# Will this change to a Trainium2 kernel pass its check?

The kernel runs 3 model parts in a row (unet, mamba780, pythia1b) on the 8 cores of one Trainium2 chip. It is written with Tile and Bass and kept as a source tree under src/, which a build step joins into one file. The check builds it, runs it in the instruction-level simulator with the race detector on, and compares the outputs with a reference. The source before the change passes.

## The change

~~~diff
--- a/src/common/consts.py
+++ b/src/common/consts.py
@@ -44,5 +44,7 @@
     v.tensor_reduce(m["sel4"], m["identf"].rearrange("p (g k) -> p k g", g=4), AX.X, ALU.add).then_inc(s.dve)
     v.wait_ge(s.dve, n.dve + 10)
     v.tensor_copy(m["sel4b"], m["sel4"]).then_inc(s.dve)
-    return n._replace(dve=n.dve + 11, pool=n.pool + 11)
+    v.wait_ge(s.pool, n.pool + 10)
+    v.tensor_copy(m["trib"], m["tri"]).then_inc(s.dve)
+    return n._replace(dve=n.dve + 12, pool=n.pool + 11)
 
--- a/src/common/kit.py
+++ b/src/common/kit.py
@@ -17,9 +17,9 @@
         self.pe, self.act, self.dve, self.pool = (tc.alloc_semaphore(f"{n}_at") for n in ("pe", "act", "dve", "pool"))
         self.par = [tc.alloc_semaphore(f"par{i}") for i in range(5)]
         self.ring = [tc.alloc_semaphore(f"ring{i}") for i in range(RING)]
-        self.sent, self.gone = (tc.alloc_semaphore(n) for n in ("sent", "gone"))
+        self.sent, self.gone, self.settled = (tc.alloc_semaphore(n) for n in ("sent", "gone", "settled"))
         self.recv = [tc.alloc_semaphore(f"recv{i}", fresh=True) for i in range(LANES)]
-        self.credit = [tc.alloc_semaphore(f"credit{i}", fresh=True) for i in range(3)]
+        self.credit = [tc.alloc_semaphore(f"credit{i}", fresh=True) for i in range(4)]
 def whole(tensor):
     return tensor[tuple(slice(None) for _ in tensor.shape)]
 class Kit:
--- a/src/mamba/block.py
+++ b/src/mamba/block.py
@@ -1,22 +1,23 @@
 from src.common import exchange
 from src.mamba import handover, out, prenorm, proj, ssd
-def run(kit, n):
-    m, s, g = kit.m, kit.s, kit.nc.gpsimd
+def project(kit, n):
     xg_at = n.dve + 2
     n = prenorm.run(kit, n)
-    n = proj.run(kit, n, xg_at)
+    return proj.run(kit, n, xg_at)
+def scan(kit, n):
+    m, s, g = kit.m, kit.s, kit.nc.gpsimd
     n = ssd.states(kit, n)
     n = ssd.chunk(kit, n, 0, n.pool)
     n = ssd.values(kit, n, 0)
+    first = n.pool
     n = handover.block(kit, n, 2, (1, 2))
-    n = ssd.chunk(kit, n, 1, n.pool - 2)
+    n = ssd.chunk(kit, n, 1, first)
+    n = out.run(kit, n, 2, 7)
     n = ssd.values(kit, n, 1)
-    for b, banks in ((0, (6, 7)), (1, (3, 4)), (3, (6, 7))):
-        n = handover.block(kit, n, b, banks)
-    g.wait_ge(s.pe, n.pe)
-    exchange.grant(kit, 2, [m["Z2"], m["Z0"], m["Z1"]])
-    n = out.run(kit, n, 2, 0)
-    n = ssd.chunk(kit, n, 2, n.pool - 3)
-    n = out.run(kit, n, 0, 1)
-    return out.run(kit, n, 1, 2)
+    for b in (0, 1, 3):
+        n = handover.block(kit, n, b, (1, 2))
+    g.wait_ge(s.act, n.act)
+    exchange.grant(kit, 3, [m["Z0"], m["Z1"]])
+    exchange.grant(kit, 0, [m["GP"]])
+    return n
 
--- a/src/mamba/config.py
+++ b/src/mamba/config.py
@@ -11,5 +11,5 @@
 }
 GA, GO, TV, TP = 0, 12, 15, 27
 ORDER = (2, 0, 1)
-PG, Z, DT, U, WO, END = 33, 39, 45, 51, 57, 58
+PG, Z, DT, U, WO, END = 34, 40, 46, 52, 58, 59
 
--- a/src/mamba/handover.py
+++ b/src/mamba/handover.py
@@ -2,6 +2,7 @@
 from src.mamba.config import COLS
 def block(kit, n, b, banks):
     nc, m, s = kit.nc, kit.m, kit.s
+    a, g = nc.scalar, nc.gpsimd
     y = m["y0n"][:, b, 0:1280].rearrange("p (r x) -> p r x", x=160)
     nc.tensor.wait_ge(s.act, n.act)
     nc.tensor.wait_ge(s.dve, n.dve)
@@ -13,21 +14,20 @@
             mm = nc.tensor.transpose(out, m["G0"][:, 5 * half + k, 128 * b : 128 * b + 128], m["identb"])
         mm.then_inc(s.pe)
     first, second = (kit.psb(i)[:, 0:640].rearrange("p (t k) -> p t k", k=128) for i in banks)
-    nc.scalar.wait_ge(s.pe, n.pe + 1)
-    nc.scalar.copy(y[:, 0:5, 0:128], first).then_inc(s.act)
-    nc.vector.wait_ge(s.pe, n.pe + 2)
-    nc.vector.tensor_copy(y[:, 5:8, 0:128], second[:, 0:3]).then_inc(s.dve)
-    for a in range(2):
-        nc.vector.tensor_copy(y[:, :, 128 + 16 * a : 144 + 16 * a], second[:, 3 + a].rearrange("p (r k) -> p r k", r=8)).then_inc(s.dve)
-    g = nc.gpsimd
-    g.wait_ge(s.act, n.act + 1)
-    g.wait_ge(s.dve, n.dve + 3)
+    a.wait_ge(s.pe, n.pe + 1)
+    a.copy(y[:, 0:5, 0:128], first).then_inc(s.act)
+    a.wait_ge(s.pe, n.pe + 2)
+    a.copy(y[:, 5:8, 0:128], second[:, 0:3]).then_inc(s.act)
+    for i in range(2):
+        a.copy(y[:, :, 128 + 16 * i : 144 + 16 * i], second[:, 3 + i].rearrange("p (r k) -> p r k", r=8)).then_inc(s.act)
+    n = n._replace(pe=n.pe + 2, act=n.act + 4)
     if b == 3:
-        return n._replace(pe=n.pe + 2, act=n.act + 1, dve=n.dve + 3)
+        return n
+    g.wait_ge(s.act, n.act)
     g.tensor_copy(m["y0n"][:, b, 1280:1536], m["y0n"][:, b, 0:256]).then_inc(s.pool)
     g.wait_ge(s.pool, n.pool + 1)
     g.tensor_copy(m["xres"][:, b], m["y0n"][:, b, bass.ds(kit.core["gpsimd"] * COLS, COLS)]).then_inc(s.pool)
-    return n._replace(pe=n.pe + 2, act=n.act + 1, dve=n.dve + 3, pool=n.pool + 2)
+    return n._replace(pool=n.pool + 2)
 def store(kit):
     out = kit.outs[0].rearrange("(b p) c -> p b c", p=128)
     kit.nc.sync.dma_start(out=out, in_=kit.m["y0n"][:, :, 0:1280])
--- a/src/mamba/out.py
+++ b/src/mamba/out.py
@@ -27,7 +27,7 @@
     v.wait_ge(s.pool, n.pool + 1)
     v.wait_ge(s.pe, n.pe + 1)
     v.scalar_tensor_tensor(m["yo"][:, b], ps, r[:, 1:2], m["xres"][:, b], ALU.mult, ALU.add).then_inc(s.dve)
-    g.wait_ge(s.credit[2], 32)
+    g.wait_ge(*((s.credit[2], 32) if b == 2 else (s.credit[3], 16)))
     g.wait_ge(s.dve, n.dve + 3)
     exchange.send(kit, ZLANE[b], m[f"Z{b}"], m["yo"][:, b])
     return n._replace(pe=n.pe + 1, dve=n.dve + 3, pool=n.pool + 1, sent=n.sent + 16)
--- a/src/mamba/plan.py
+++ b/src/mamba/plan.py
@@ -1,59 +1,62 @@
-from src.common.arena import BF16, F32, M_OUT, M_PRE, M_PROJ, M_SSD, P_LN, U_AT, U_IN, U_O
+from src.common.arena import BF16, F32, M_OUT, M_PRE, M_PROJ, M_SSD, P_AT, P_END, U_IN, U_O
 D = 168064
 S = 5120
 V = 69824
+C = 209312
 ROWS = [
     ("mz", 51200, (128, 12, 392), BF16, U_IN, M_PROJ),
     ("mu", 60608, (128, 12, 384), BF16, U_IN, M_PROJ),
     ("mpg", V, (128, 12, 256), BF16, U_IN, M_PROJ),
     ("mwo", 76928, (128, 24, 192), BF16, U_IN, M_OUT),
     ("G0", 30720, (128, 10, 512), BF16, U_O, M_SSD),
-    ("y0n", D, (128, 4, 1536), BF16, M_SSD, M_OUT),
+    ("y0n", D, (128, 4, 1536), BF16, M_SSD, P_END),
     ("xg", D + 12288, (128, 12, 384), BF16, M_PRE, M_PROJ),
     ("up", D + 21504, (128, 5, 388), BF16, M_PROJ, M_PROJ),
-    ("uS", D + 25408, (128, 5, 384), BF16, M_PROJ, M_SSD),
-    ("sz", D + 29248, (128, 3, 384), BF16, M_PROJ, M_SSD),
+    ("uS", D + 25408, (128, 5, 384), BF16, M_PROJ, P_AT),
+    ("sz", D + 29248, (128, 3, 384), BF16, M_PROJ, P_AT),
     ("rbc", D + 31552, (128, 384), F32, M_PRE, M_PROJ),
-    ("t1", D + 33088, (128, 384), F32, M_SSD, M_SSD),
-    ("yb", D + 34624, (128, 384), BF16, M_SSD, M_SSD),
+    ("t1", D + 33088, (128, 384), F32, M_SSD, P_AT),
+    ("yb", D + 34624, (128, 384), BF16, M_SSD, P_AT),
     ("sqb", 40960, (128, 10, 384), BF16, M_PRE, M_PRE),
     ("dup", D, (128, 384), BF16, M_PRE, M_PRE),
     ("dg", 0, (128, 20, 128), BF16, M_PRE, M_PROJ),
     ("mrows", 50560, (128, 128), BF16, U_IN, M_PRE),
-    ("pm", S, (128, 36), F32, M_PRE, M_SSD),
+    ("pm", S, (128, 36), F32, M_PRE, P_AT),
     ("rst", S + 160, (128, 3), F32, M_PRE, M_PROJ),
-    ("mrs", S + 192, (128, 3, 2), F32, M_OUT, M_OUT),
+    ("mrs", S + 192, (128, 3, 2), F32, M_OUT, P_AT),
     ("dtb", 50816, (128, 6), BF16, U_IN, M_PROJ),
     ("alog", 50848, (128, 6), BF16, U_IN, M_PROJ),
-    ("skp", 50880, (128, 6), BF16, U_IN, M_SSD),
+    ("skp", 50880, (128, 6), BF16, U_IN, P_AT),
     ("aneg", S + 320, (128, 6), F32, M_PRE, M_PROJ),
     ("wts", S + 352, (128, 10), BF16, M_PRE, M_PRE),
     ("dx", S + 384, (128, 3, 6), F32, M_PROJ, M_PROJ),
     ("dl", S + 480, (128, 3, 6), F32, M_PROJ, M_PROJ),
-    ("dt", S + 576, (128, 3, 6), F32, M_PROJ, M_SSD),
+    ("dt", S + 576, (128, 3, 6), F32, M_PROJ, P_AT),
     ("dA", S + 672, (128, 3, 6), F32, M_PROJ, M_SSD),
     ("lr", S + 768, (128, 3, 6), F32, M_PROJ, M_SSD),
-    ("nlr", S + 864, (128, 3, 6), F32, M_PROJ, M_SSD),
-    ("elr", S + 960, (128, 3, 6), F32, M_PROJ, M_SSD),
+    ("nlr", S + 864, (128, 3, 6), F32, M_PROJ, P_AT),
+    ("elr", S + 960, (128, 3, 6), F32, M_PROJ, P_AT),
     ("dte", S + 1056, (128, 3, 6), F32, M_PROJ, M_SSD),
-    ("ec", S + 1152, (128, 3, 6), F32, M_PROJ, M_SSD),
-    ("vT", S + 1312, (128, 3, 384), BF16, M_PROJ, M_SSD),
-    ("vdt", S + 3616, (128, 3, 384), BF16, M_PROJ, M_SSD),
-    ("vs", S + 5920, (128, 3, 384), BF16, M_PROJ, M_SSD),
-    ("fd", S + 8224, (128, 6, 128), BF16, M_PROJ, M_SSD),
-    ("lk", 47136, (128, 2, 6, 128), BF16, M_PROJ, M_SSD),
+    ("ec", S + 1152, (128, 3, 6), F32, M_PROJ, P_AT),
+    ("dAb", C, (128, 2, 18), BF16, M_PROJ, P_AT),
+    ("trib", C + 96, (128, 128), BF16, U_IN, P_AT),
+    ("vT", S + 1312, (128, 3, 384), BF16, M_PROJ, P_AT),
+    ("vdt", S + 3616, (128, 3, 384), BF16, M_PROJ, P_AT),
+    ("vs", S + 5920, (128, 3, 384), BF16, M_PROJ, P_AT),
+    ("fd", S + 8224, (128, 6, 128), BF16, M_PROJ, P_AT),
+    ("lk", 47136, (128, 2, 6, 128), BF16, M_PROJ, P_AT),
     ("vde", V, (128, 2, 384), BF16, M_SSD, M_SSD),
     ("pn", V + 1536, (128, 2, 128), BF16, M_SSD, M_SSD),
-    ("gT", V + 2048, (128, 3, 128), BF16, M_SSD, M_SSD),
-    ("H", V + 2816, (128, 2, 384), BF16, M_SSD, M_SSD),
-    ("ys", V + 4352, (128, 3, 400), BF16, M_SSD, M_SSD),
+    ("gT", V + 2048, (128, 3, 128), BF16, M_SSD, P_AT),
+    ("H", V + 2816, (128, 2, 384), BF16, M_SSD, P_AT),
+    ("ys", V + 4352, (128, 3, 400), BF16, M_SSD, P_AT),
     ("Y2", 40960, (128, 8, 386), BF16, M_PROJ, M_OUT),
-    ("Y0", D + 12288, (128, 8, 386), BF16, M_SSD, M_OUT),
-    ("Y1", 60608, (128, 8, 386), BF16, M_SSD, M_OUT),
-    ("xres", 66784, (128, 3, 192), BF16, M_SSD, M_OUT),
-    ("yo", 67936, (128, 3, 192), BF16, M_SSD, M_OUT),
-    ("Z2", 27648, (128, 8, 192), BF16, M_OUT, P_LN),
-    ("Z0", 30720, (128, 8, 192), BF16, M_OUT, P_LN),
-    ("Z1", 0, (128, 8, 192), BF16, M_OUT, P_LN),
+    ("Y0", D + 12288, (128, 8, 386), BF16, M_SSD, P_AT),
+    ("Y1", D + 18464, (128, 8, 386), BF16, M_SSD, P_AT),
+    ("xres", C + 352, (128, 3, 192), BF16, M_SSD, P_AT),
+    ("yo", C + 1504, (128, 3, 192), BF16, M_SSD, P_AT),
+    ("Z2", 27648, (128, 8, 192), BF16, M_OUT, P_END),
+    ("Z0", 30720, (128, 8, 192), BF16, M_OUT, P_END),
+    ("Z1", 0, (128, 8, 192), BF16, M_OUT, P_END),
 ]
 
--- a/src/mamba/proj.py
+++ b/src/mamba/proj.py
@@ -2,7 +2,7 @@
 from src.common.kit import ACT, ALU
 from src.mamba import prenorm
 from src.mamba.config import DT, PG, U, Z
-PE_END, ACT_END, DVE_END, POOL_END = 22, 26, 29, 3
+PE_END, ACT_END, DVE_END, POOL_END = 22, 26, 32, 3
 Z_PE, Z_ACT, Z_DVE = {2: 4, 0: 6, 1: 8}, {2: 3, 0: 5, 1: 6}, {2: 2, 0: 4, 1: 5}
 Z_BANK = {2: 2, 0: 3, 1: 4}
 def weights(kit, first):
@@ -35,7 +35,9 @@
     for i, bank in enumerate(banks):
         for h in range(3):
             ps = kit.ps[bank][:, 128 * h : 128 * h + 128]
-            nc.tensor.matmul(ps, m["dA"][:, b, 3 * i + h : 3 * i + h + 1].to_broadcast([128, 128]), m["tri"], start=True, stop=False)
+            for half in range(2):
+                col = 6 * b + 3 * i + h
+                nc.tensor.matmul(ps, m["dAb"][:, half, col : col + 1].to_broadcast([128, 128]), m["trib"], start=half == 0, stop=False)
             mm = nc.tensor.matmul(ps, m["identb"], m["fence"], start=False, stop=True)
         mm.then_inc(kit.s.pe)
 def run_pe(kit, n, xg_at):
@@ -65,22 +67,23 @@
         mm = pe.matmul(kit.ps[7][:, part], m["uS"][:, 3, part], m["uS"][:, 4, part], start=True, stop=True)
     mm.then_inc(s.pe)
     turn(kit, 5, 3, (0, 1))
+    tile(kit, 1, m["mu"], 128)
     dve(7)
     flat = m["dA"].rearrange("p b h -> p (b h)")
     pe.matmul(kit.ps[6][:, 0:18], m["tri"], flat, start=True, stop=True)
     pe.matmul(kit.ps[6][:, 32:50], m["onesf"][:, 0:1].to_broadcast([128, 128]), flat, start=True, stop=True).then_inc(s.pe)
-    tile(kit, 1, m["mu"], 128)
     dve(8)
     act(3)
     conv(kit, 2, 0)
     act(6)
+    dve(11)
     decays(kit, (3, 4), 2)
     tile(kit, 0, m["mu"], 256)
     dve(12)
     conv(kit, 1, 1)
     act(21)
     turn(kit, 2, 0, (0, 1, 2))
-    dve(20)
+    dve(23)
     act(11)
     conv(kit, 5, 2)
     act(22)
@@ -98,7 +101,7 @@
         dve(Z_DVE[b])
         a.activation(m["sz"][:, b], kit.ps[Z_BANK[b]][:, 0:384], ACT.Silu, scale=m["rst"][:, b : b + 1]).then_inc(s.act)
     def by_position(group, bank, k):
-        dve(23 + 3 * k)
+        dve(26 + 3 * k)
         a.copy(m["vT"][:, :, 128 * k : 128 * k + 128], kit.psb(bank)[:, 0:384].rearrange("p (b c) -> p b c", b=3)).then_inc(s.act)
     silu_conv(5, 5, 3)
     silu_gate(2)
@@ -116,7 +119,7 @@
     pe(11)
     a.copy(m["pn"].rearrange("p b c -> p (b c)"), kit.psb(5)[:, 0:256]).then_inc(s.act)
     flat = lambda name: m[name].rearrange("p b h -> p (b h)")
-    dve(11)
+    dve(15)
     a.activation(flat("ec"), kit.ps[6][:, 32:50], ACT.Exp).then_inc(s.act)
     a.activation(flat("elr"), flat("lr"), ACT.Exp).then_inc(s.act)
     a.activation(flat("dte"), flat("dte"), ACT.Exp).then_inc(s.act)
@@ -167,23 +170,30 @@
     v.tensor_tensor(m["dA"], m["dt"], m["aneg"].unsqueeze(1).to_broadcast([128, 3, 6]), ALU.mult).then_inc(s.dve)
     scaled(9, 0, 0)
     flat = lambda name: m[name].rearrange("p b h -> p (b h)")
-    pe(12)
+    v.wait_ge(s.dve, n.dve + 7)
+    v.tensor_copy(m["dAb"][:, 0], flat("dA")).then_inc(s.dve)
+    v.wait_ge(s.dve, n.dve + 9)
+    v.tensor_tensor(flat("dx"), flat("dA"), m["dAb"][:, 0], ALU.subtract).then_inc(s.dve)
+    v.wait_ge(s.dve, n.dve + 10)
+    v.tensor_copy(m["dAb"][:, 1], flat("dx")).then_inc(s.dve)
+    scaled(12, 1, 1)
+    pe(13)
     v.tensor_copy(flat("lr"), kit.ps[6][:, 0:18]).then_inc(s.dve)
     v.tensor_scalar_mul(flat("nlr"), kit.ps[6][:, 0:18], -1.0).then_inc(s.dve)
-    v.wait_ge(s.dve, n.dve + 9)
+    v.wait_ge(s.dve, n.dve + 13)
     v.tensor_tensor(flat("dte"), kit.ps[6][:, 32:50], flat("lr"), ALU.subtract).then_inc(s.dve)
-    scaled(13, 1, 1)
     act(14)
     v.tensor_tensor(m["dte"], m["dte"], m["dt"], ALU.mult).then_inc(s.dve)
     links(kit, 2, 0, n.act + 14)
     scaled(17, 0, 2)
-    v.wait_ge(s.dve, n.dve + 13)
+    v.wait_ge(s.dve, n.dve + 16)
     factors(0, 2, 19)
     factors(1, 1, 21)
     factors(2, 5, 22)
 def run_pool(kit, n):
-    kit.nc.gpsimd.wait_ge(kit.s.pe, n.pe + 17)
+    kit.nc.gpsimd.wait_ge(kit.s.pe, n.pe + 20)
     exchange.grant(kit, 1, [kit.m["Y2"], kit.m["Y0"], kit.m["Y1"]])
+    exchange.grant(kit, 2, [kit.m["Z2"]])
     for k in range(3):
         kit.nc.gpsimd.wait_ge(kit.s.act, n.act + (23, 25, 26)[k])
         skip(kit, 2, slice(128 * k, 128 * k + 128), 2 * k, 2)
--- a/src/pythia/block.py
+++ b/src/pythia/block.py
@@ -1,20 +1,26 @@
+from src.mamba import out, ssd
 from src.pythia import attn, ffn, final, norm
-def run(kit, n):
+def project(kit, n):
     ready = n.dve + 24
     n = norm.run(kit, n)
     n = attn.project(kit, n, ready)
-    qkv = n
-    n = ffn.up(kit, n, ready + 16)
+    return ffn.up(kit, n, ready + 16), n
+def attend(kit, n, qkv, values):
     up = n
     n = attn.combine(kit, n, qkv.act, qkv.dve)
-    n = attn.scores(kit, n, n.dve)
+    combined = n.dve
+    n = ssd.chunk(kit, n, 2, values)
+    n = attn.scores(kit, n, combined)
     n = attn.turn(kit, n)
     n = ffn.hidden(kit, n, up.act, up.dve)
     hid = n.act - 1
     n = attn.softmax(kit, n)
+    n = out.run(kit, n, 0, 0)
     ffn.down(kit, hid)
     n = attn.weighted(kit, n)
     n = attn.values(kit, n, n.dve)
-    n = ffn.attended(kit, n, n.dve)
+    mixed = n.dve
+    n = out.run(kit, n, 1, 0)
+    n = ffn.attended(kit, n, mixed)
     return final.run(kit, n)
 
--- a/src/pythia/config.py
+++ b/src/pythia/config.py
@@ -17,5 +17,5 @@
 }
 PARAMS = (("g_a", 16), ("b_a", 16), ("g_m", 16), ("b_m", 16), ("b_o", 16), ("b_down", 16), ("b_up", 8))
 GA, BA, GM, BM, BO, BD, BU = 0, 16, 32, 48, 64, 80, 96
-K, V, QKV, UP, OUT, DOWN, END = 32, 58, 59, 62, 66, 67, 70
+K, V, QKV, UP, OUT, DOWN, END = 32, 33, 59, 62, 66, 67, 71
 
--- a/src/pythia/ffn.py
+++ b/src/pythia/ffn.py
@@ -39,10 +39,10 @@
     return mm
 def down(kit, act):
     pe, m, s = kit.nc.tensor, kit.m, kit.s
-    for load in range(DOWN, DOWN + 3):
+    for load in range(DOWN, DOWN + 4):
         pe.wait_ge(s.ring[load % 8], 16 * (load // 8 + 1))
     pe.wait_ge(s.act, act)
-    rows = [m["pdA"][:, 0], m["pdA"][:, 1], m["pdB"][:, 0]] + [m["pdC"][:, k] for k in range(5)]
+    rows = [m[name][:, k] for name, count in (("pdA", 2), ("pdB", 1), ("pdC", 2), ("pdD", 3)) for k in range(count)]
     for k in range(8):
         product(kit, k, m["hid"][:, k], rows[k], k in (6, 7))
 def attended(kit, n, dve):
--- a/src/pythia/norm.py
+++ b/src/pythia/norm.py
@@ -36,6 +36,7 @@
     v.bn_aggr(st[:, 24:26], st[:, 0:24]).then_inc(s.dve)
     v.wait_ge(s.dve, n.dve + 5)
     v.tensor_scalar_add(st[:, 26:27], st[:, 25:26], EPS).then_inc(s.dve)
+    nc.gpsimd.wait_ge(s.pool, n.pool)
     nc.gpsimd.wait_ge(s.dve, n.dve + 6)
     nc.gpsimd.tensor_tensor(st[:, 27:28], st[:, 26:27], m["mhalf"][R], ALU.pow).then_inc(s.pool)
     rows = kit.ps[4][:, 0:64].rearrange("p (i k) -> p i k", i=2)
--- a/src/pythia/plan.py
+++ b/src/pythia/plan.py
@@ -10,33 +10,34 @@
     ("pwo", 86144, (128, 2, 2048), BF16, M_SSD, P_FF),
     ("pdB", 94336, (128, 1, 2048), BF16, M_SSD, P_FF),
     ("pdA", 51200, (128, 2, 2048), BF16, M_SSD, P_FF),
-    ("pdC", 180352, (128, 5, 2048), BF16, P_LN, P_FF),
+    ("pdC", 60608, (128, 2, 2048), BF16, M_SSD, P_FF),
+    ("pdD", 110720, (128, 3, 2048), BF16, P_AT, P_FF),
     ("prows", C, (128, 128), BF16, U_IN, P_LN),
     ("brow", C + 256, (1, 768), BF16, U_IN, P_QKV),
     ("cs", C + 1792, (128, 2, 32), BF16, U_IN, P_QKV),
     ("pp", C + 1920, (128, 112), F32, U_O, P_END),
     ("xh", 3072, (128, 12, 32), F32, P_LN, P_LN),
-    ("xs", 4608, (128, 12, 32), BF16, P_LN, P_END),
-    ("hA", 5376, (128, 16, 32), BF16, P_LN, P_QKV),
-    ("hM", 6400, (128, 16, 32), BF16, P_LN, P_FF),
-    ("qT", 7424, (128, 2, 32), BF16, P_QKV, P_AT),
-    ("qkvT", 7552, (128, 6, 32), F32, P_QKV, P_AT),
-    ("sall", 8320, (32, 132), F32, P_QKV, P_AT),
-    ("pr", 8864, (32, 132), F32, P_AT, P_AT),
-    ("pTb", 9408, (128, 32), BF16, P_AT, P_AT),
-    ("mixT", 9472, (128, 2, 32), BF16, P_AT, P_FF),
-    ("sx", 9600, (32, 8), F32, P_AT, P_AT),
-    ("s32", 9632, (128, 32), F32, P_AT, P_AT),
-    ("prod", 9760, (128, 2, 32), F32, P_QKV, P_AT),
-    ("lst", 10016, (128, 32), F32, P_LN, P_LN),
-    ("dsb", 10144, (128, 2048), BF16, P_FF, P_FF),
-    ("qkvp", T, (128, 3, 256), BF16, P_QKV, P_QKV),
-    ("rt", T + 1536, (128, 4, 2, 32), F32, P_QKV, P_QKV),
-    ("upS", T + 2560, (128, 1024), BF16, P_FF, P_FF),
-    ("pre", T + 4608, (128, 8, 32), F32, P_FF, P_FF),
-    ("hid", T + 5632, (128, 8, 32), BF16, P_FF, P_FF),
-    ("part", T + 6144, (128, 16, 24), BF16, P_END, P_END),
-    ("fin", T + 6912, (128, 16, 24), BF16, P_END, P_END),
+    ("xs", 192704, (128, 12, 32), BF16, P_LN, P_END),
+    ("hA", 68800, (128, 16, 32), BF16, P_LN, P_QKV),
+    ("hM", 69824, (128, 16, 32), BF16, P_LN, P_FF),
+    ("lst", 211968, (128, 32), F32, P_LN, P_LN),
+    ("qkvp", 199616, (128, 3, 256), BF16, P_QKV, P_QKV),
+    ("rt", 59392, (128, 4, 2, 32), F32, P_QKV, P_QKV),
+    ("qT", 4608, (128, 2, 32), BF16, P_QKV, P_AT),
+    ("s32", 4736, (128, 32), F32, P_QKV, P_AT),
+    ("prod", 4864, (128, 2, 32), F32, P_QKV, P_AT),
+    ("qkvT", 39936, (128, 6, 32), F32, P_QKV, P_AT),
+    ("pTb", 40704, (128, 32), BF16, P_AT, P_AT),
+    ("mixT", 40768, (128, 2, 32), BF16, P_AT, P_FF),
+    ("sx", 40896, (32, 8), F32, P_AT, P_AT),
+    ("sall", 70848, (32, 132), F32, P_AT, P_AT),
+    ("pr", 68800, (32, 132), F32, P_AT, P_AT),
+    ("upS", T, (128, 1024), BF16, P_QKV, P_FF),
+    ("dsb", T + 2048, (128, 2048), BF16, P_FF, P_FF),
+    ("pre", 3072, (128, 8, 32), F32, P_AT, P_FF),
+    ("hid", 4096, (128, 8, 32), BF16, P_AT, P_FF),
+    ("part", 59392, (128, 16, 24), BF16, P_END, P_END),
+    ("fin", 3072, (128, 16, 24), BF16, P_END, P_END),
     ("orow", T, (24, 2048), BF16, P_END, P_END),
     ("bsum", C + 2368, (128, 16), F32, U_O, P_END),
     ("GP", 33792, (128, 8, 384), BF16, P_LN, P_END),
--- a/src/pythia/weights.py
+++ b/src/pythia/weights.py
@@ -12,7 +12,7 @@
 def rest(kit, name, at):
     m, ins = kit.m, kit.ins
     down = stream.rows(ins["pythia1b_w_down"])
-    src = {"pwo": stream.rows(ins["pythia1b_w_o"]), "pdA": down[:, 0:2], "pdB": down[:, 2:3], "pdC": down[:, 3:8]}
+    src = {"pwo": stream.rows(ins["pythia1b_w_o"]), "pdA": down[:, 0:2], "pdB": down[:, 2:3], "pdC": down[:, 3:5], "pdD": down[:, 5:8]}
     return stream.issue(kit, at, [(m[name], src[name])])
 PARAM_LOADS = len(PARAMS) + 5
 def parameters(kit):
--- a/src/schedule.py
+++ b/src/schedule.py
@@ -1,6 +1,6 @@
 from src.common import consts, exchange, pe, stream
 from src.common.kit import N
-from src.mamba import block, handover, out, prenorm
+from src.mamba import block, handover, out, prenorm, proj
 from src.mamba import plan as mamba_plan
 from src.mamba import weights as mamba_weights
 from src.pythia import block as pythia_block
@@ -10,6 +10,7 @@
 from src.pythia.config import END, K, OUT, V
 from src.unet import attn, conv, intake, output, weights
 from src.unet import plan as unet_plan
+GRANTS = 8
 ROWS = [*consts.ROWS, *unet_plan.ROWS, *mamba_plan.ROWS, *pythia_plan.ROWS]
 def early_loads(kit):
     recv = kit.s.recv
@@ -18,11 +19,11 @@
     mamba_weights.params(kit)
     stream.hold(kit, recv[2], 64)
     pythia_weights.cache(kit, "pK", K)
+    pythia_weights.cache(kit, "pV", V)
     pythia_weights.parameters(kit)
     stream.hold(kit, recv[2], 112)
     mamba_weights.run(kit)
     stream.hold(kit, recv[5], 48)
-    pythia_weights.cache(kit, "pV", V)
     pythia_weights.first(kit)
 def unet(kit, n):
     n = consts.build(kit, n)
@@ -34,31 +35,45 @@
     n = cache.turn(kit, n, range(3), (2, 6))
     n = output.run(kit, n)
     return cache.turn(kit, n, range(3, 6), (2, 6))
+def settle(kit, n):
+    g, s = kit.nc.gpsimd, kit.s
+    for lane, count in ((6, 64), (5, 64), (7, 16), (0, 128)):
+        g.wait_ge(s.recv[lane], count)
+    g.wait_ge(s.sent, n.sent)
+    g.wait_ge(s.gone, 16 * GRANTS)
+    for i in range(8):
+        g.wait_ge(s.ring[i], 16 * ((END - 1 - i) // 8 + 1))
+    g.sem_inc(s.settled, 1)
 def run(kit):
-    g, s = kit.nc.gpsimd, kit.s
-    with kit.tc.tile_critical(name="all"):
+    s, m, done = kit.s, kit.m, {}
+    with kit.tc.tile_critical(name="all", done=done):
         n = unet(kit, N())
         turned = n.pe
         n = norm.setup(kit, n, 4)
         n = prenorm.setup(kit, n)
         pe.warm(kit, 1, 20)
+        n = block.project(kit, n)
         stream.hold(kit, s.pe, turned)
         at = pythia_weights.rest(kit, "pwo", OUT)
         at = pythia_weights.rest(kit, "pdB", at)
-        n = block.run(kit, n)
-        exchange.grant(kit, 0, [kit.m["GP"]])
-        stream.hold(kit, s.pe, n.pe)
-        at = pythia_weights.rest(kit, "pdA", at)
-        pythia_weights.rest(kit, "pdC", at)
-        n = pythia_block.run(kit, n)
-        for lane, count in ((6, 64), (5, 64), (7, 16), (0, 128)):
-            g.wait_ge(s.recv[lane], count)
-        g.wait_ge(s.sent, n.sent)
-        g.wait_ge(s.gone, 112)
-        for i in range(8):
-            g.wait_ge(s.ring[i], 16 * ((END - 1 - i) // 8 + 1))
+        for name, group in (("pdA", 8), ("pdC", 17)):
+            stream.hold(kit, s.pe, n.pe - proj.PE_END + group)
+            at = pythia_weights.rest(kit, name, at)
+        n = block.scan(kit, n)
+        values = n.pool - 4
+        rows = n
+        n, qkv = pythia_block.project(kit, n)
+        stream.hold(kit, s.pe, qkv.pe)
+        pythia_weights.rest(kit, "pdD", at)
+        n = pythia_block.attend(kit, n, qkv, values)
+        settle(kit, n)
+        done[s.act, rows.act] = [m["y0n"]]
+        done[s.pool, rows.pool] = [m["y0n"]]
+        done[s.act, n.act] = done[s.dve, n.dve] = [m["orow"]]
+        done[s.pool, n.pool] = []
+        done[s.settled, 1] = [ap for name, ap in m.items() if name not in ("y0n", "orow")] + kit.ps
     handover.store(kit)
     for b in range(3):
         out.store(kit, b)
-    kit.nc.sync.dma_start(out=kit.outs[2], in_=kit.m["orow"])
+    kit.nc.sync.dma_start(out=kit.outs[2], in_=m["orow"])
 
--- a/src/unet/conv.py
+++ b/src/unet/conv.py
@@ -85,7 +85,7 @@
     n = groupnorm.moments(kit, n._replace(pe=n.pe + 4, act=n.act + 1, dve=at + 1), 0, 2)
     gain, shift = ((G2, B2), (G3, B3))[rnd - 1]
     n = groupnorm.affine(kit, n, m["pc"][:, gain], m["pc"][:, shift], m["aff"][:, rnd], banks[4], EPS, IDLE[rnd - 1])
-    pe_warm.warm(kit, IDLE[rnd - 1], 14)
+    pe_warm.warm(kit, IDLE[rnd - 1], 16)
     g.wait_ge(s.dve, n.dve)
     share.affine(kit, rnd)
     return n._replace(sent=n.sent + (144 if rnd == 2 else 96))
--- a/src/unet/intake.py
+++ b/src/unet/intake.py
@@ -11,25 +11,24 @@
         v.memset(ap, 0.0).then_inc(s.dve)
     nc.tensor.wait_ge(s.pool, consts.IDENT)
     nc.tensor.wait_ge(s.ring[X], 16)
-    for lo, hi, ps in ((0, 128, main), (128, 160, rem)):
+    for lo, hi, ps in ((128, 160, rem), (0, 128, main)):
         for b in range(4):
             mm = nc.tensor.transpose(ps[:, 128 * b : 128 * b + 128], m["xo"][:, b, lo:hi], m["identb"])
         mm.then_inc(s.pe)
-    for group, dst, ps in ((1, m["hs"][:, 0:512], main), (2, m["hr"], rem)):
+    for group, dst, ps in ((1, m["hr"], rem), (2, m["hs"][:, 0:512], main)):
         a.wait_ge(s.pe, n.pe + group)
         a.copy(dst, ps).then_inc(s.act)
     v.wait_ge(s.dve, n.dve + 1)
     v.wait_ge(s.act, n.act + 1)
+    v.bn_stats(m["bn"][0:32, 1, 0:6], m["hr"]).then_inc(s.dve)
+    v.wait_ge(s.act, n.act + 2)
     v.bn_stats(m["bn"][:, 0, 0:6], m["hs"][:, 0:512]).then_inc(s.dve)
-    v.wait_ge(s.act, n.act + 2)
-    v.bn_stats(m["bn"][0:32, 1, 0:6], m["hr"]).then_inc(s.dve)
-    for count, send in ((1, share.main), (2, share.rem)):
-        g.wait_ge(s.act, n.act + count)
-        for i in range(2):
-            send(kit, 0, i)
-    n = n._replace(pe=n.pe + 2, act=n.act + 2, dve=n.dve + 5, sent=n.sent + 64)
-    n = groupnorm.moments(kit, n, 0, 1)
-    return groupnorm.moments(kit, n, 1, 1)
+    g.wait_ge(s.act, n.act + 2)
+    share.rem(kit, 0, 0)
+    share.main(kit, 0, 0)
+    n = n._replace(pe=n.pe + 2, act=n.act + 2, dve=n.dve + 5, sent=n.sent + 32)
+    n = groupnorm.moments(kit, n, 1, 1)
+    return groupnorm.moments(kit, n, 0, 1)
 def parameters(kit, n):
     nc, m, s = kit.nc, kit.m, kit.s
     v, k = nc.vector, len(PARAMS)
@@ -64,9 +63,11 @@
     n = groupnorm.affine(kit, n, m["pc"][:, G1], m["pc"][:, B1], m["aff"][:, 0], kit.ps[7][:, 256:264], EPS, 1)
     g.wait_ge(s.dve, n.dve)
     share.affine(kit, 0)
+    share.rem(kit, 0, 1)
+    share.main(kit, 0, 1)
     kit.core["gpsimd"] = g.partition_id()
-    n = head_parameters(kit, n._replace(sent=n.sent + 32))
-    pe_warm.warm(kit, 1, 14)
+    n = head_parameters(kit, n._replace(sent=n.sent + 64))
+    pe_warm.warm(kit, 1, 20)
     n = share.normalize(kit, n, 0)
     n = share.silu(kit, n, 0)
     g.wait_ge(s.dve, n.dve)
--- a/src/unet/weights.py
+++ b/src/unet/weights.py
@@ -22,6 +22,8 @@
 def convs(kit):
     begin(kit)
     conv(kit, "c1", C1)
+    for lane in range(3):
+        stream.hold(kit, kit.s.recv[lane], 32)
     conv(kit, "c2", C2)
 def heads(kit, name, at):
     core, loads = kit.core["sync"], []
~~~

## Review

The diff moves ssd.chunk for i = 2 (block 1 by ORDER) behind the Pythia projections and changes its last argument from n.pool - 3 to values, and chunk 1 gets first. This look, from src/mamba/block.py in the diff, asks which waits, banks and tiles src/mamba/ssd.py uses in chunk and values.

~~~text
$ cat -n src/mamba/ssd.py | sed -n '1,80p'
1	from src.common import exchange
2	from src.common.arena import F32
3	from src.common.kit import ACT, ALU
4	from src.mamba import proj
5	from src.mamba.config import GO, ORDER
6	LANE = {2: 3, 0: 4, 1: 2}
7	INSIDE, BEFORE, DECAY, TURNED = (0, 5, 0), (3, None, 3), (None, (1, 2), (1, 2)), (4, 4, 6)
8	def wide(col):
9	    return col.unsqueeze(2).to_broadcast([128, 6, 64])
10	def heads(ap):
11	    return ap.rearrange("p (h e) -> p h e", h=6)
12	def states(kit, n):
13	    nc, m, s = kit.nc, kit.m, kit.s
14	    v = nc.vector
15	    nc.tensor.wait_ge(s.act, n.act)
16	    nc.tensor.wait_ge(s.dve, n.dve)
17	    for b in range(2):
18	        mm = nc.tensor.matmul(kit.ps[6 + b][:, 0:384], m["pn"][:, b], m["vde"][:, b], start=True, stop=True)
19	    mm.then_inc(s.pe)
20	    v.wait_ge(s.pe, n.pe + 1)
21	    v.tensor_tensor(heads(m["t1"]), heads(kit.ps[6][:, 0:384]), wide(m["ec"][:, 1]), ALU.mult).then_inc(s.dve)
22	    v.wait_ge(s.dve, n.dve + 1)
23	    v.tensor_tensor(m["H"][:, 1], m["t1"], kit.ps[7][:, 0:384], ALU.add).then_inc(s.dve)
24	    nc.scalar.wait_ge(s.dve, n.dve + 1)
25	    nc.scalar.copy(m["H"][:, 0], kit.ps[6][:, 0:384]).then_inc(s.act)
26	    return n._replace(pe=n.pe + 1, act=n.act + 1, dve=n.dve + 2)
27	def values(kit, n, b):
28	    g, m, s = kit.nc.gpsimd, kit.m, kit.s
29	    g.tensor_tensor(heads(m["vdt"][:, b]), heads(m["vT"][:, b]), wide(m["dt"][:, b]), ALU.mult).then_inc(s.pool)
30	    proj.skip(kit, b, slice(0, 384), 0, 6)
31	    return n._replace(pool=n.pool + 2)
32	def quadratic(kit, n, i, values_at, links_at):
33	    nc, m, s = kit.nc, kit.m, kit.s
34	    pe, b = nc.tensor, ORDER[i]
35	    inside = kit.ps[INSIDE[i]][:, 0:384]
36	    pe.wait_ge(s.pool, values_at)
37	    pe.wait_ge(s.dve, links_at)
38	    pe.matmul(inside, m["identb"], m["vs"][:, b], start=True, stop=False)
39	    for h in range(6):
40	        part = slice(64 * h, 64 * h + 64)
41	        mm = pe.matmul(inside[:, part], m["lk"][:, i % 2, h], m["vdt"][:, b, part], start=False, stop=h == 5)
42	    mm.then_inc(s.pe)
43	    if b:
44	        pe.matmul(kit.ps[BEFORE[i]][:, 0:384], m["uS"][:, 4, 128 * b : 128 * b + 128], m["H"][:, b - 1], start=True, stop=True).then_inc(s.pe)
45	def gated(kit, n, i, groups):
46	    v, m, s = kit.nc.vector, kit.m, kit.s
47	    b = ORDER[i]
48	    inside = kit.ps[INSIDE[i]][:, 0:384]
49	    v.wait_ge(s.pe, groups[-1])
50	    if b:
51	        v.tensor_tensor(heads(m["t1"]), heads(kit.ps[BEFORE[i]][:, 0:384]), wide(m["elr"][:, b]), ALU.mult).then_inc(s.dve)
52	        v.wait_ge(s.dve, n.dve + 1)
53	        v.tensor_tensor(m["t1"], m["t1"], inside, ALU.add).then_inc(s.dve)
54	        v.wait_ge(s.dve, n.dve + 2)
55	        v.tensor_tensor(m["yb"], m["t1"], m["sz"][:, b], ALU.mult).then_inc(s.dve)
56	    else:
57	        v.tensor_tensor(m["yb"], inside, m["sz"][:, b], ALU.mult).then_inc(s.dve)
58	    return n._replace(dve=n.dve + (3 if b else 1))
59	def chunk(kit, n, i, values_at):
60	    nc, m, s = kit.nc, kit.m, kit.s
61	    pe, v, g, b = nc.tensor, nc.vector, nc.gpsimd, ORDER[i]
62	    if i:
63	        pe.wait_ge(s.act, n.act)
64	        pe.wait_ge(s.dve, n.dve)
65	        proj.decays(kit, DECAY[i], b)
66	        kit.nc.scalar.wait_ge(s.dve, n.dve)
67	        proj.fades(kit, n, b, (1, 2), DECAY[i])
68	        proj.links(kit, b, i % 2, n.act)
69	        n = n._replace(pe=n.pe + 2, act=n.act + 6, dve=n.dve + 6)
70	    quadratic(kit, n, i, values_at, n.dve)
71	    groups = [n.pe + 1, n.pe + 2] if b else [n.pe + 1]
72	    n = gated(kit, n, i, groups)._replace(pe=groups[-1])
73	    ys = m["ys"][:, i]
74	    nc.scalar.wait_ge(s.dve, n.dve)
75	    nc.scalar.activation(m["t1"], m["yb"], ACT.Square, accum_out=ys[:, 384:386].bitcast(F32)).then_inc(s.act)
76	    pe.wait_ge(s.dve, n.dve)
77	    ps = kit.psb(TURNED[i])
78	    for k in range(3):
79	        mm = pe.transpose(ps[:, 128 * k : 128 * k + 128], m["yb"][:, 128 * k : 128 * k + 128], m["identb"])
80	    mm.then_inc(s.pe)
~~~

The lines showed chunk 1 decaying into banks 1 and 2 and summing in bank 5, and chunk 2 using banks 3 and 0, with turned rows in 4 and 6. Handover now uses banks 1 and 2, which fades receives. This look asks how ssd.chunk ends: its gpsimd waits, the credit it takes, its final counts.

~~~text
$ cat -n src/mamba/ssd.py | sed -n '80,110p'
80	    mm.then_inc(s.pe)
81	    v.wait_ge(s.pe, n.pe + 1)
82	    for k in range(3):
83	        part = slice(128 * k, 128 * k + 128)
84	        v.tensor_scalar_mul(ys[:, part], ps[:, part], m["pm"][:, GO + k : GO + k + 1]).then_inc(s.dve)
85	    g.wait_ge(s.credit[1], 32)
86	    g.wait_ge(s.act, n.act + 1)
87	    g.wait_ge(s.dve, n.dve + 3)
88	    exchange.send(kit, LANE[b], m[f"Y{b}"].bitcast(F32), ys[:, 0:386].bitcast(F32))
89	    return n._replace(pe=n.pe + 1, act=n.act + 1, dve=n.dve + 3, sent=n.sent + 16)
~~~

The closing lines showed gpsimd waiting for credit[1] at 32 before each Y send. The diff leaves credit[2] at 32 for block 2, adds credit[3] at 16, and raises gone to 16 times 8. This look, from exchange.grant in the diff, asks which semaphores one grant adds to.

~~~text
$ cat -n src/common/exchange.py | sed -n '1,70p'
1	def grant(kit, which, bufs):
2	    kit.nc.gpsimd.remote_sem_update_broadcast(kit.s.credit[which], kit.s.gone, release=bufs)
3	def broadcast(kit, lane, dst, src, pattern, **sizes):
4	    kit.nc.gpsimd.remote_dma_broadcast_einops(dst, src, remote_sem=kit.s.recv[lane], local_sem=kit.s.sent, repeat=pattern, sizes=sizes or None)
5	def send(kit, lane, dst, src):
6	    broadcast(kit, lane, dst, src, "R p c -> S p R c")
7	def send_rem(kit, lane, dst, src):
8	    for a in range(2):
9	        broadcast(kit, lane, dst[:, 8 + a], src[16 * a : 16 * a + 16], "R p c -> S (R p) c")
10	def send_woven(kit, lane, dst, src):
11	    broadcast(kit, lane, dst, src, "R (k t) c -> S (R k) t c", k=16)
~~~

exchange.grant is one remote update on credit[which] counted on gone, with the buffers as release; the amount is not in those lines. Thresholds 16 and 32 and GRANTS = 8 depend on how many grants each credit gets. This look asks where all grants and waits on credit, gone, recv and settled stand in src.

~~~text
$ grep -rnE 'grant\(|credit|s\.gone|settled|GRANTS|s\.recv\[|LANE *=|\.release|hold\(' src
src/mamba/proj.py:186:    exchange.grant(kit, 1, [kit.m["Y2"], kit.m["Y0"], kit.m["Y1"]])
src/mamba/handover.py:9:        nc.tensor.wait_ge(s.recv[6], 48)
src/mamba/block.py:17:    exchange.grant(kit, 2, [m["Z2"], m["Z0"], m["Z1"]])
src/mamba/ssd.py:6:LANE = {2: 3, 0: 4, 1: 2}
src/mamba/ssd.py:85:    g.wait_ge(s.credit[1], 32)
src/mamba/out.py:7:ZLANE = {2: 5, 0: 6, 1: 7}
src/mamba/out.py:12:    v.wait_ge(s.recv[LANE[b]], GATHERED[b])
src/mamba/out.py:19:    pe.wait_ge(s.recv[LANE[b]], GATHERED[b])
src/mamba/out.py:30:    g.wait_ge(s.credit[2], 32)
src/mamba/prenorm.py:33:        engine.wait_ge(s.recv[5], 48)
src/pythia/norm.py:22:        engine.wait_ge(s.recv[5], 64)
src/pythia/final.py:7:    g.wait_ge(s.credit[0], 48)
src/pythia/final.py:13:    pe.wait_ge(s.recv[0], 128)
src/schedule.py:19:    stream.hold(kit, recv[2], 64)
src/schedule.py:22:    stream.hold(kit, recv[2], 112)
src/schedule.py:24:    stream.hold(kit, recv[5], 48)
src/schedule.py:45:        stream.hold(kit, s.pe, turned)
src/schedule.py:49:        exchange.grant(kit, 0, [kit.m["GP"]])
src/schedule.py:50:        stream.hold(kit, s.pe, n.pe)
src/schedule.py:55:            g.wait_ge(s.recv[lane], count)
src/schedule.py:57:        g.wait_ge(s.gone, 112)
src/common/kit.py:22:        self.credit = [tc.alloc_semaphore(f"credit{i}", fresh=True) for i in range(3)]
src/common/stream.py:2:def hold(kit, sem, value):
src/common/exchange.py:1:def grant(kit, which, bufs):
src/common/exchange.py:2:    kit.nc.gpsimd.remote_sem_update_broadcast(kit.s.credit[which], kit.s.gone, release=bufs)
src/common/exchange.py:4:    kit.nc.gpsimd.remote_dma_broadcast_einops(dst, src, remote_sem=kit.s.recv[lane], local_sem=kit.s.sent, repeat=pattern, sizes=sizes or None)
src/unet/intake.py:73:    exchange.grant(kit, 0, [m["G"]])
src/unet/output.py:9:    pe.wait_ge(s.recv[2], 128)
src/unet/output.py:10:    pe.wait_ge(s.recv[3], 16)
src/unet/output.py:24:    pe.wait_ge(s.recv[4], 16)
src/unet/output.py:41:    g.wait_ge(s.credit[2], 16)
src/unet/attn.py:155:    exchange.grant(kit, 1, [m["Gm"]])
src/unet/attn.py:159:    exchange.grant(kit, 2, [m["G0"]])
src/unet/attn.py:160:    g.wait_ge(s.credit[1], 16)
src/unet/conv.py:72:    g.wait_ge(s.credit[0], 16 * rnd)
src/unet/conv.py:97:    exchange.grant(kit, 0, [kit.m["G"]])
src/unet/share.py:30:    v.wait_ge(s.recv[2], COUNT[rnd])
src/unet/share.py:32:        v.wait_ge(s.recv[i], COUNT[rnd])
~~~

The list shows three grants of credit[0], two each of [1] and [2] at call level; with credit[3] this gives 8, if conv.py line 97 runs once. Hazards: PSUM banks shared by ssd.chunk 2, out.run and attention, mwo after M_OUT, mu and mz reuse. From attend in the diff: which banks, tiles and counts does attn use?

~~~text
$ cat -n src/pythia/attn.py | sed -n '8,87p'
8	    for load in range(QKV, QKV + 3):
9	        pe.wait_ge(s.ring[load % 8], 16 * (load // 8 + 1))
10	    pe.wait_ge(s.par[4], 16 * PARAM_LOADS)
11	    for t in range(16):
12	        pe.wait_ge(s.dve, ready - 15 + t)
13	        g = slice(32 * (t % 4), 32 * (t % 4) + 32)
14	        for ps, a, b in halves:
15	            pe.matmul(ps[g], m["hA"][:, t], m["pqkv"][:, t, a:b], start=t < 4, stop=t >= 12 and t % 4 != 0)
16	    for ps, a, b in halves:
17	        mm = pe.matmul(ps[0:32], m["ones"][0:1, 0:32], m["brow"][:, a:b], start=False, stop=True)
18	    mm.then_inc(s.pe)
19	    qk = kit.ps[5].rearrange("p (i e) -> p i e", i=2)
20	    lo, hi = qk[:, :, 0:32], qk[:, :, 32:64]
21	    cos, sin = (m["cs"][:, i : i + 1].to_broadcast([128, 2, 32]) for i in range(2))
22	    v.wait_ge(s.pe, n.pe + 1)
23	    for i, (a, b) in enumerate(((lo, cos), (hi, sin), (hi, cos), (lo, sin))):
24	        v.tensor_tensor(m["rt"][:, i], a, b, ALU.mult).then_inc(s.dve)
25	    v.tensor_copy(m["qkvp"][:, 0:2, 64:256], qk[:, :, 64:256]).then_inc(s.dve)
26	    v.wait_ge(s.dve, n.dve + 4)
27	    v.tensor_tensor(m["qkvp"][:, 0:2, 0:32], m["rt"][:, 0], m["rt"][:, 1], ALU.subtract).then_inc(s.dve)
28	    v.tensor_tensor(m["qkvp"][:, 0:2, 32:64], m["rt"][:, 2], m["rt"][:, 3], ALU.add).then_inc(s.dve)
29	    nc.scalar.wait_ge(s.pe, n.pe + 1)
30	    nc.scalar.copy(m["qkvp"][:, 2], kit.ps[6][:, 0:256]).then_inc(s.act)
31	    return n._replace(pe=n.pe + 1, act=n.act + 1, dve=n.dve + 7)
32	def combine(kit, n, act, dve):
33	    nc, m, s = kit.nc, kit.m, kit.s
34	    v = nc.vector
35	    flat, ps = m["qkvp"].rearrange("p k e -> p (k e)"), kit.ps[4][:, 0:192]
36	    nc.tensor.wait_ge(s.act, act)
37	    nc.tensor.wait_ge(s.dve, dve)
38	    for i in range(6):
39	        mm = nc.tensor.matmul(ps[:, 32 * i : 32 * i + 32], flat[:, 128 * i : 128 * i + 128], m["sel4b"], start=True, stop=True)
40	    mm.then_inc(s.pe)
41	    v.wait_ge(s.pe, n.pe + 1)
42	    v.tensor_copy(m["qT"], ps[:, 0:64].rearrange("p (e t) -> p e t", e=2)).then_inc(s.dve)
43	    v.tensor_copy(m["qkvT"].rearrange("p k t -> p (k t)"), ps).then_inc(s.dve)
44	    v.memset(m["s32"], 0.0).then_inc(s.dve)
45	    v.wait_ge(s.dve, n.dve + 2)
46	    v.tensor_tensor(m["prod"], m["qkvT"][:, 0:2], m["qkvT"][:, 2:4], ALU.mult).then_inc(s.dve)
47	    return n._replace(pe=n.pe + 1, dve=n.dve + 4)
48	def scores(kit, n, dve):
49	    nc, m, s = kit.nc, kit.m, kit.s
50	    pe, out = nc.tensor, kit.ps[5][:, 0:32]
51	    pe.wait_ge(s.dve, dve - 3)
52	    for b in range(24):
53	        t = FIRST + b
54	        for e in range(2):
55	            pe.matmul(out[:, t : t + 1], m["KT"][:, b, e], m["qT"][:, e, t : t + 1], start=e == 0, stop=e == 1)
56	    pe.wait_ge(s.dve, dve)
57	    for e in range(2):
58	        mm = pe.matmul(kit.ps[6][0:32, 256:257], m["prod"][:, e], m["onesf"][:, 0:1], start=e == 0, stop=e == 1)
59	    mm.then_inc(s.pe)
60	    return n._replace(pe=n.pe + 1)
61	def turn(kit, n):
62	    nc, m, s = kit.nc, kit.m, kit.s
63	    v = nc.vector
64	    v.wait_ge(s.pe, n.pe)
65	    v.tensor_copy(m["s32"][:, FIRST:], kit.ps[5][:, FIRST:32]).then_inc(s.dve)
66	    nc.tensor.wait_ge(s.dve, n.dve + 1)
67	    nc.tensor.transpose(kit.ps[6][0:32, 0:128], m["s32"], m["identf"]).then_inc(s.pe)
68	    v.wait_ge(s.pe, n.pe + 1)
69	    v.tensor_copy(m["sall"][:, 0:128], kit.ps[6][0:32, 0:128]).then_inc(s.dve)
70	    v.tensor_copy(m["sall"][:, 128:129], kit.ps[6][0:32, 256:257]).then_inc(s.dve)
71	    return n._replace(pe=n.pe + 1, dve=n.dve + 3)
72	def softmax(kit, n):
73	    nc, m, s = kit.nc, kit.m, kit.s
74	    v, sx, p = nc.vector, m["sx"], m["pr"][:, 0:129]
75	    v.wait_ge(s.dve, n.dve)
76	    v.tensor_reduce(sx[:, 0:1], m["sall"][:, 0:129], AX.X, ALU.max, negate=True).then_inc(s.dve)
77	    v.wait_ge(s.dve, n.dve + 1)
78	    v.tensor_scalar_mul(sx[:, 1:2], sx[:, 0:1], 0.0625).then_inc(s.dve)
79	    nc.scalar.wait_ge(s.dve, n.dve + 2)
80	    nc.scalar.activation(p, m["sall"][:, 0:129], ACT.Exp, bias=sx[:, 1:2], scale=0.0625, accum_out=sx[:, 2:3]).then_inc(s.act)
81	    v.wait_ge(s.act, n.act + 1)
82	    v.reciprocal(sx[:, 3:4], sx[:, 2:3]).then_inc(s.dve)
83	    v.wait_ge(s.dve, n.dve + 3)
84	    v.tensor_scalar_mul(p, p, sx[:, 3:4]).then_inc(s.dve)
85	    return n._replace(act=n.act + 1, dve=n.dve + 4)
86	def weighted(kit, n):
87	    nc, m, s = kit.nc, kit.m, kit.s
~~~

attn.py reads qkvp in combine, writes qkvT and qT there, and uses banks 4, 5 and 6; scores waits on dve - 3 and dve, which combined supplies. Chunk 2 takes banks 1, 2, 0, 3, 6 and both later out.run calls take bank 0. From ffn.down in the diff: which banks hold open sums between down and attended?

~~~text
$ cat -n src/pythia/ffn.py | sed -n '1,70p'
1	from src.common.kit import ACT, ALU
2	from src.pythia.config import BU, DOWN, FIRST, OUT, UP
3	BANKS = (1, 2, 3, 7)
4	def up(kit, n, ready):
5	    nc, m, s = kit.nc, kit.m, kit.s
6	    pe = nc.tensor
7	    for load in range(UP, UP + 4):
8	        pe.wait_ge(s.ring[load % 8], 16 * (load // 8 + 1))
9	    for t in range(16):
10	        pe.wait_ge(s.dve, ready - 15 + t)
11	        g = slice(32 * (t % 4), 32 * (t % 4) + 32)
12	        for i in range(2):
13	            mm = pe.matmul(kit.ps[(3, 7)[i]][g], m["hM"][:, t], m["pup"][:, t, 512 * i : 512 * i + 512], start=t < 4, stop=t >= 12)
14	    mm.then_inc(s.pe)
15	    nc.vector.wait_ge(s.pe, n.pe + 1)
16	    nc.vector.tensor_copy(m["upS"][:, 0:512], kit.ps[3]).then_inc(s.dve)
17	    nc.scalar.wait_ge(s.pe, n.pe + 1)
18	    nc.scalar.copy(m["upS"][:, 512:1024], kit.ps[7]).then_inc(s.act)
19	    return n._replace(pe=n.pe + 1, act=n.act + 1, dve=n.dve + 1)
20	def hidden(kit, n, act, dve):
21	    nc, m, s = kit.nc, kit.m, kit.s
22	    ps = kit.ps[1][:, 0:256]
23	    nc.tensor.wait_ge(s.act, act)
24	    nc.tensor.wait_ge(s.dve, dve)
25	    for k in range(8):
26	        mm = nc.tensor.matmul(ps[:, 32 * k : 32 * k + 32], m["upS"][:, 128 * k : 128 * k + 128], m["sel4b"], start=True, stop=True)
27	    mm.then_inc(s.pe)
28	    bias = m["pp"][:, BU : BU + 8].unsqueeze(2).to_broadcast([128, 8, 32])
29	    nc.vector.wait_ge(s.pe, n.pe + 1)
30	    nc.vector.tensor_tensor(m["pre"], ps.rearrange("p (k t) -> p k t", k=8), bias, ALU.add).then_inc(s.dve)
31	    nc.scalar.wait_ge(s.dve, n.dve + 1)
32	    nc.scalar.activation(m["hid"], m["pre"], ACT.Gelu_apprx_tanh).then_inc(s.act)
33	    nc.scalar.activation(m["sx"][:, 4:5], m["mhalf"][0:32], ACT.Exp).then_inc(s.act)
34	    return n._replace(pe=n.pe + 1, act=n.act + 2, dve=n.dve + 1)
35	def product(kit, i, lhs, rhs, last):
36	    g = slice(32 * (i % 4), 32 * (i % 4) + 32)
37	    for k, bank in enumerate(BANKS):
38	        mm = kit.nc.tensor.matmul(kit.ps[bank][g], lhs, rhs[:, 512 * k : 512 * k + 512], start=i < 4, stop=last)
39	    return mm
40	def down(kit, act):
41	    pe, m, s = kit.nc.tensor, kit.m, kit.s
42	    for load in range(DOWN, DOWN + 3):
43	        pe.wait_ge(s.ring[load % 8], 16 * (load // 8 + 1))
44	    pe.wait_ge(s.act, act)
45	    rows = [m["pdA"][:, 0], m["pdA"][:, 1], m["pdB"][:, 0]] + [m["pdC"][:, k] for k in range(5)]
46	    for k in range(8):
47	        product(kit, k, m["hid"][:, k], rows[k], k in (6, 7))
48	def attended(kit, n, dve):
49	    nc, m, s = kit.nc, kit.m, kit.s
50	    pe = nc.tensor
51	    pe.wait_ge(s.ring[OUT % 8], 16 * (OUT // 8 + 1))
52	    pe.wait_ge(s.dve, dve)
53	    for e in range(2):
54	        mm = product(kit, 8 + e, m["mixT"][:, e], m["pwo"][:, e], True)
55	    mm.then_inc(s.pe)
56	    for k, bank in enumerate(BANKS):
57	        out = m["dsb"][:, 512 * k : 512 * k + 512]
58	        engine = (nc.vector, nc.scalar)[k % 2]
59	        engine.wait_ge(s.pe, n.pe + 1)
60	        (nc.scalar.copy(out, kit.ps[bank]).then_inc(s.act) if k % 2 else nc.vector.tensor_copy(out, kit.ps[bank]).then_inc(s.dve))
61	    for c in range(16):
62	        if c % 4 == 0:
63	            pe.wait_ge(*((s.act, n.act + c // 8 + 1) if c // 4 % 2 else (s.dve, n.dve + c // 8 + 1)))
64	        mm = pe.matmul(kit.ps[4][:, 32 * c : 32 * c + 32], m["dsb"][:, 128 * c : 128 * c + 128], m["sel4b"], start=True, stop=True)
65	    mm.then_inc(s.pe)
66	    nc.vector.wait_ge(s.pe, n.pe + 2)
67	    nc.vector.tensor_copy(m["part"], kit.ps[4].rearrange("p (c t) -> p c t", c=16)[:, :, FIRST:]).then_inc(s.dve)
68	    return n._replace(pe=n.pe + 2, act=n.act + 2, dve=n.dve + 3)
~~~

Open sums lie in banks 1, 2, 3 and 7, so out.run in bank 0 avoids them. mwo keeps its row 76928 to M_OUT while out.run for blocks 0 and 1 now runs in attend. upS moved to T. This look, from the pythia plan in the diff, asks what T and C are, and what covers 76928, 110720 and 209312.

~~~text
$ cat -n src/pythia/plan.py | sed -n '1,50p'
1	from src.common.arena import BF16, F32, M_SSD, P_AT, P_END, P_FF, P_LN, P_QKV, U_IN, U_O
2	C = 206848
3	T = 40960
4	ROWS = [
5	    ("pK", 86144, (128, 24, 256), BF16, U_IN, U_O),
6	    ("pV", 98432, (128, 24, 256), BF16, U_IN, P_AT),
7	    ("pqkv", 110720, (128, 16, 768), BF16, U_IN, P_QKV),
8	    ("pup", 135296, (128, 16, 1024), BF16, U_IN, P_FF),
9	    ("KT", 15360, (128, 24, 2, 128), BF16, U_O, P_AT),
10	    ("pwo", 86144, (128, 2, 2048), BF16, M_SSD, P_FF),
11	    ("pdB", 94336, (128, 1, 2048), BF16, M_SSD, P_FF),
12	    ("pdA", 51200, (128, 2, 2048), BF16, M_SSD, P_FF),
13	    ("pdC", 180352, (128, 5, 2048), BF16, P_LN, P_FF),
14	    ("prows", C, (128, 128), BF16, U_IN, P_LN),
15	    ("brow", C + 256, (1, 768), BF16, U_IN, P_QKV),
16	    ("cs", C + 1792, (128, 2, 32), BF16, U_IN, P_QKV),
17	    ("pp", C + 1920, (128, 112), F32, U_O, P_END),
18	    ("xh", 3072, (128, 12, 32), F32, P_LN, P_LN),
19	    ("xs", 4608, (128, 12, 32), BF16, P_LN, P_END),
20	    ("hA", 5376, (128, 16, 32), BF16, P_LN, P_QKV),
21	    ("hM", 6400, (128, 16, 32), BF16, P_LN, P_FF),
22	    ("qT", 7424, (128, 2, 32), BF16, P_QKV, P_AT),
23	    ("qkvT", 7552, (128, 6, 32), F32, P_QKV, P_AT),
24	    ("sall", 8320, (32, 132), F32, P_QKV, P_AT),
25	    ("pr", 8864, (32, 132), F32, P_AT, P_AT),
26	    ("pTb", 9408, (128, 32), BF16, P_AT, P_AT),
27	    ("mixT", 9472, (128, 2, 32), BF16, P_AT, P_FF),
28	    ("sx", 9600, (32, 8), F32, P_AT, P_AT),
29	    ("s32", 9632, (128, 32), F32, P_AT, P_AT),
30	    ("prod", 9760, (128, 2, 32), F32, P_QKV, P_AT),
31	    ("lst", 10016, (128, 32), F32, P_LN, P_LN),
32	    ("dsb", 10144, (128, 2048), BF16, P_FF, P_FF),
33	    ("qkvp", T, (128, 3, 256), BF16, P_QKV, P_QKV),
34	    ("rt", T + 1536, (128, 4, 2, 32), F32, P_QKV, P_QKV),
35	    ("upS", T + 2560, (128, 1024), BF16, P_FF, P_FF),
36	    ("pre", T + 4608, (128, 8, 32), F32, P_FF, P_FF),
37	    ("hid", T + 5632, (128, 8, 32), BF16, P_FF, P_FF),
38	    ("part", T + 6144, (128, 16, 24), BF16, P_END, P_END),
39	    ("fin", T + 6912, (128, 16, 24), BF16, P_END, P_END),
40	    ("orow", T, (24, 2048), BF16, P_END, P_END),
41	    ("bsum", C + 2368, (128, 16), F32, U_O, P_END),
42	    ("GP", 33792, (128, 8, 384), BF16, P_LN, P_END),
43	]
~~~

T is 40960 and C is 206848, so upS and dsb lie over Y2, pdD lies over pqkv, and no row printed here covers mwo; the unet and consts rows were not in those lines. From proj.py in the diff: which groups end the reads of mz, mu, xg and up that pdA, pdC and the grants rely on?

~~~text
$ cat -n src/mamba/proj.py | sed -n '8,87p'
8	def weights(kit, first):
9	    for load in range(first, first + 6):
10	        kit.nc.tensor.wait_ge(kit.s.ring[load % 8], 16 * (load // 8 + 1))
11	def tile(kit, bank, w, lo, xg_at=None):
12	    nc, m, s = kit.nc, kit.m, kit.s
13	    for t in range(12):
14	        if xg_at is not None:
15	            nc.tensor.wait_ge(s.dve, xg_at + t)
16	        mm = nc.tensor.matmul(kit.ps[bank][:, 0:384], w[:, t, lo : lo + 128], m["xg"][:, t], start=t == 0, stop=t == 11)
17	    mm.then_inc(s.pe)
18	def gate(kit, b):
19	    nc, m = kit.nc, kit.m
20	    for t in range(12):
21	        mm = nc.tensor.matmul(kit.ps[Z_BANK[b]][:, 0:390], m["xg"][:, t, 128 * b : 128 * b + 128], m["mz"][:, t, 0:390], start=t == 0, stop=t == 11)
22	    mm.then_inc(kit.s.pe)
23	def conv(kit, bank, k):
24	    nc, m = kit.nc, kit.m
25	    for j in range(4):
26	        mm = nc.tensor.matmul(kit.ps[bank][:, 0:384], m["dg"][:, 4 * k + j], m["up"][:, k, j : j + 384], start=j == 0, stop=j == 3)
27	    mm.then_inc(kit.s.pe)
28	def turn(kit, bank, k, chunks):
29	    nc, m = kit.nc, kit.m
30	    for i, b in enumerate(chunks):
31	        mm = nc.tensor.transpose(kit.psb(bank)[:, 128 * i : 128 * i + 128], m["uS"][:, k, 128 * b : 128 * b + 128], m["identb"])
32	    mm.then_inc(kit.s.pe)
33	def decays(kit, banks, b):
34	    nc, m = kit.nc, kit.m
35	    for i, bank in enumerate(banks):
36	        for h in range(3):
37	            ps = kit.ps[bank][:, 128 * h : 128 * h + 128]
38	            nc.tensor.matmul(ps, m["dA"][:, b, 3 * i + h : 3 * i + h + 1].to_broadcast([128, 128]), m["tri"], start=True, stop=False)
39	            mm = nc.tensor.matmul(ps, m["identb"], m["fence"], start=False, stop=True)
40	        mm.then_inc(kit.s.pe)
41	def run_pe(kit, n, xg_at):
42	    nc, m, s = kit.nc, kit.m, kit.s
43	    pe = nc.tensor
44	    act, dve = (lambda k: pe.wait_ge(s.act, n.act + k)), (lambda k: pe.wait_ge(s.dve, n.dve + k))
45	    weights(kit, PG)
46	    act(0)
47	    tile(kit, 0, m["mpg"], 0, xg_at)
48	    prenorm.row(kit, n._replace(pe=n.pe + 1))
49	    tile(kit, 1, m["mpg"], 128)
50	    weights(kit, Z)
51	    weights(kit, DT)
52	    gate(kit, 2)
53	    dve(1)
54	    conv(kit, 5, 3)
55	    gate(kit, 0)
56	    dve(3)
57	    act(1)
58	    conv(kit, 6, 4)
59	    gate(kit, 1)
60	    weights(kit, U)
61	    tile(kit, 0, m["mu"], 0)
62	    act(4)
63	    for b in range(3):
64	        part = slice(128 * b, 128 * b + 128)
65	        mm = pe.matmul(kit.ps[7][:, part], m["uS"][:, 3, part], m["uS"][:, 4, part], start=True, stop=True)
66	    mm.then_inc(s.pe)
67	    turn(kit, 5, 3, (0, 1))
68	    dve(7)
69	    flat = m["dA"].rearrange("p b h -> p (b h)")
70	    pe.matmul(kit.ps[6][:, 0:18], m["tri"], flat, start=True, stop=True)
71	    pe.matmul(kit.ps[6][:, 32:50], m["onesf"][:, 0:1].to_broadcast([128, 128]), flat, start=True, stop=True).then_inc(s.pe)
72	    tile(kit, 1, m["mu"], 128)
73	    dve(8)
74	    act(3)
75	    conv(kit, 2, 0)
76	    act(6)
77	    decays(kit, (3, 4), 2)
78	    tile(kit, 0, m["mu"], 256)
79	    dve(12)
80	    conv(kit, 1, 1)
81	    act(21)
82	    turn(kit, 2, 0, (0, 1, 2))
83	    dve(20)
84	    act(11)
85	    conv(kit, 5, 2)
86	    act(22)
87	    turn(kit, 1, 1, (0, 1, 2))
~~~

Groups 8, 17 and 20 end mz, mu with xg, and up, if prenorm.row is one group. Chunk 2 leaves DVE reading psb(6) columns 0 to 384 while scores writes bank 6 column 256 after waiting for combined. From that pair: do docs order PSUM accesses by bytes or by whole bank?

~~~text
$ grep -rnE '(same|whole|per|one|entire|2 ?KB?|2KiB|zero).{0,30}(bank|zero region)|bank.{0,60}(race|conflict|collision|concurrent|granular|same time|overlap)' docs
(library or docs, not printed)
~~~

docs/trainium-docs/memories/02-psum.md lines 183 to 206 answer the question: for accesses of two engines that nothing orders, the race detector judges by bank and 32-partition quadrant, not by bytes (line 206). The chunk 2 pair of bank 6 is therefore the heaviest hazard. This look asks which accesses of which engines that rule covers.

~~~text
$ cat -n docs/trainium-docs/memories/02-psum.md | sed -n '183,212p'
(library or docs, not printed)
~~~

The same lines of 02-psum.md make the mapping of names to banks decisive, since chunk writes kit.psb(6) and scores writes kit.ps[6]. This look, from the diff of src/common/kit.py, asks whether psb(i) and ps[i] are one bank and whether the kit adds any waits of its own between engines.

~~~text
$ cat -n src/common/kit.py | sed -n '1,70p'
1	from typing import NamedTuple
2	from concourse import mybir
3	from src.common import arena
4	ACT = mybir.ActivationFunctionType
5	ALU = mybir.AluOpType
6	AX = mybir.AxisListType
7	RING = 8
8	LANES = 8
9	class N(NamedTuple):
10	    pe: int = 0
11	    act: int = 0
12	    dve: int = 0
13	    pool: int = 0
14	    sent: int = 0
15	class Sems:
16	    def __init__(self, tc):
17	        self.pe, self.act, self.dve, self.pool = (tc.alloc_semaphore(f"{n}_at") for n in ("pe", "act", "dve", "pool"))
18	        self.par = [tc.alloc_semaphore(f"par{i}") for i in range(5)]
19	        self.ring = [tc.alloc_semaphore(f"ring{i}") for i in range(RING)]
20	        self.sent, self.gone = (tc.alloc_semaphore(n) for n in ("sent", "gone"))
21	        self.recv = [tc.alloc_semaphore(f"recv{i}", fresh=True) for i in range(LANES)]
22	        self.credit = [tc.alloc_semaphore(f"credit{i}", fresh=True) for i in range(3)]
23	def whole(tensor):
24	    return tensor[tuple(slice(None) for _ in tensor.shape)]
25	class Kit:
26	    def __init__(self, tc, ins, outs, rows):
27	        self.tc, self.nc = tc, tc.nc
28	        self.ins = {k: whole(v) for k, v in ins.items()}
29	        self.outs = [whole(o) for o in outs]
30	        self.m = arena.place(tc.nc, rows)
31	        self.ps = arena.banks(tc.nc)
32	        self.s = Sems(tc)
33	        self.core = {}
34	    def psb(self, bank):
35	        return self.ps[bank].bitcast(arena.BF16)
~~~

kit.py line 35 answers that psb(i) is ps[i] bitcast, and those lines add no waits, so chunk 2 and scores meet in bank 6. Still open is the deadlock risk of the diff's hold for lanes 0 to 2 at 32 ahead of c2. This look asks what round 0 sends and awaits on those lanes.

~~~text
$ cat -n src/unet/share.py | sed -n '1,50p'
1	from src.common import exchange
2	from src.common.kit import ACT, ALU
3	from src.unet.config import SPLIT
4	COUNT = (32, 64, 112)
5	CHUNKS = (0, 2, 4, 7, 10)
6	def parts(rnd):
7	    return (0, SPLIT[rnd]), (SPLIT[rnd], 512)
8	def chunk(t):
9	    return 1 + (t >= 2) + (t >= 4) + (t >= 7)
10	def send_main(kit, rnd, lane, dst, src):
11	    (exchange.send_woven if rnd < 2 else exchange.send)(kit, lane, dst[:, 0:8], src)
12	def send_rem(kit, rnd, lane, dst, src):
13	    if rnd < 2:
14	        exchange.send_woven(kit, lane, dst[:, 8:10], src)
15	    else:
16	        exchange.send_rem(kit, lane, dst, src)
17	def affine(kit, rnd):
18	    aff, dst = kit.m["aff"][:, rnd], kit.m["AF"][:, rnd]
19	    send_main(kit, rnd, 2, dst, aff[:, 0])
20	    send_rem(kit, rnd, 2, dst, aff[0:32, 1])
21	def main(kit, rnd, i):
22	    lo, hi = parts(rnd)[i]
23	    send_main(kit, rnd, i, kit.m["G"][:, :, lo:hi], kit.m["hs"][:, lo:hi])
24	def rem(kit, rnd, i):
25	    lo, hi = parts(rnd)[i]
26	    send_rem(kit, rnd, i, kit.m["G"][:, :, lo:hi], kit.m["hr"][:, lo:hi])
27	def normalize(kit, n, rnd):
28	    v, m, s = kit.nc.vector, kit.m, kit.s
29	    af = m["AF"][:, rnd]
30	    v.wait_ge(s.recv[2], COUNT[rnd])
31	    for i, (lo, hi) in enumerate(parts(rnd)):
32	        v.wait_ge(s.recv[i], COUNT[rnd])
33	        for t in range(10):
34	            v.tensor_scalar(m["hp"][:, t, 2 + lo : 2 + hi], m["G"][:, t, lo:hi], af[:, t, 0:1], af[:, t, 1:2], ALU.mult, ALU.add).then_inc(s.dve)
35	    return n._replace(dve=n.dve + 20)
36	def silu(kit, n, rnd):
37	    a, m, s = kit.nc.scalar, kit.m, kit.s
38	    for i, (lo, hi) in enumerate(parts(rnd)):
39	        for c in range(4):
40	            a.wait_ge(s.dve, n.dve - 20 + 10 * i + CHUNKS[c + 1])
41	            tiles = m["hp"][:, CHUNKS[c] : CHUNKS[c + 1], 2 + lo : 2 + hi]
42	            a.activation(tiles, tiles, ACT.Silu).then_inc(s.act)
43	    return n._replace(act=n.act + 8)
~~~

share.py answers that round 0 fills lanes 0 to 2 with 32 each (COUNT, lines 18 to 26), so the new hold can be met without c2. The bank 6 pair stays unordered. The lines of out.py, tile_critical with done, arena and unet placement were not read. Question for the check: does the detector report bank 6?

## Verdict

1. The diff puts ssd.chunk for block 1 (i = 2) between attn.combine and attn.scores, and passes scores the older count combined.

2. Chunk 2 transposes into psb(6) (ssd.py lines 7, 77-80; kit.py line 35). DVE reads those columns on 128 partitions (lines 81-84).

3. scores then writes ps[6][0:32, 256:257] on PE (attn.py lines 57-58). Its waits, dve - 3 and dve (lines 51, 56), use combined, which precedes chunk 2's DVE reads. PE's last DVE wait in chunk 2 (line 76) also precedes them. DVE waits for the transposes, but PE does not wait for DVE's reads. Previously chunk 2 ran in the Mamba block, and scores received n.dve directly after combine.

4. Columns are disjoint, but 02-psum.md line 206 says that for unordered accesses of two engines the detector judges bank and quadrant. Quadrant 0 of bank 6 is shared, so this hazard should fire.

5. Other hazards: banks 1, 2, 3 and 7 hold the feed-forward sums (ffn.py line 3), and the later out.run takes bank 0. If prenorm.row is one group, mz ends at group 8, mu at 17, up at 20, matching pdA, pdC and the grants. upS follows Y2, and pdD waits for qkv.pe over pqkv. Lanes 0 to 2 reach 32 in round 0 (share.py lines 18-26).

6. Still open: done in tile_critical, arena limits, unet rows near 209312, out.py and dx reuse. They weigh less than step 3.

Forecast: data race.

## The check

~~~text
tile_stack_unet_mamba780_pythia1b.py: 36 modules, 1820 lines
E   concourse.bass_interp.WorkerRaceCondition: Worker process crashed during simulation: 1 (exit code 1), 2 (exit code 1), 3 (exit code 1), 4 (exit code 1), 5 (exit code 1), 6 (exit code 1), 7 (exit code 1), 8 (exit code 1)
E   Worker 1 raised bass_rust.PsumBankConflict: PSUM bank conflict (core 0): PE WRITE(bank6) and the earlier DVE READ(bank6) both use PSUM bank 6, partitions 0-31, and nothing orders them: the earlier instruction is DVE instruction #318 and engine PE is only synchronized with DVE instructions through #317. Two engines may not access one 2048-byte PSUM bank within the same 32-partition quadrant at the same time, reads included and whether or not their bytes overlap (here partitions 0-127 on DVE and 0-31 on PE): the bank is one single-ported RAM per partition and the hardware does not arbitrate. On trn2 the NEFF runs to completion and NRT reports TRAINIUM_NC_ERROR_TYPE_PSUM_COLLISION (NRT_EXEC_COMPLETED_WITH_ERR, code 1004), a colliding read can return corrupted data and a colliding Activation or DVE write is mostly dropped; measured for every pairing of a PE write, an Activation read or write and a DVE read or write in one block, clean across quadrants and across banks. Order the two with a semaphore wait, or put them on different banks. (neuron-cc's scheduler fences such pairs, in a 
E   Prior Instruction I-2511 : DVE TensorScalarPtr wait:S[pe_at]>=110 out=[dt.bfloat16@timed_kernel/ys_187_set+800:[[1200, 128], [1, 128]]] in=[dt.bfloat16@bank6_set:[[1024, 128], [1, 128]], dt.float32@timed_kernel/pm_159_set+12:[[36, 128], [1, 1]]] op0=AluOpType.mult reverse0=False op1=AluOpType.bypass reverse1=False apply_transpose=False is_tensor_scalar_addr=False is_scalar_tensor_tensor=False is_tensor_tensor_scan=False negate_second_output=False  update:S[dve_at]++1 layer=timed_kernel
E   Current Instruction I-2568 :  PE Matmult wait:S[dve_at]>=308 out=[dt.float32@bank6_set+256:[[512, 32], [1, 1]]] in=[dt.float32@timed_kernel/onesf_99_set:[[32, 128], [1, 1]], dt.float32@timed_kernel/prod_219_set:[[64, 128], [1, 32]]] start_tensor_calc=True stop_tensor_calc=False tile_size=(128, 32) tile_position=(0, 0)  layer=timed_kernel
E   Prior READ AP: PhysicalAccessPattern(ap=[[1024, 128], [1, 128]], offset=0, dtype=dt.bfloat16, dynamic_ap_info=None, memref='bank6', memsetref='bank6_set', shape_register=None, bass_ap=None)
E   Current WRITE AP: PhysicalAccessPattern(ap=[[512, 32], [1, 1]], offset=256, dtype=dt.float32, dynamic_ap_info=None, memref='bank6', memsetref='bank6_set', shape_register=None, bass_ap=None)
E   Prior Instruction Traceback:
E     File "test_sim_stack_unet_mamba780_pythia1b.py", line 1161, in test_tile_stack_unet_mamba780_pythia1b
E       _rtest()
E     File "test_sim_stack_unet_mamba780_pythia1b.py", line 867, in test_tile_stack_unet_mamba780_pythia1b
E       _ret = tile_stack_unet_mamba780_pythia1b_kernel(tc, ins, outs)
E     File "src/main.py:10, in tile_stack_unet_mamba780_pythia1b_kernel
E       schedule__run(kit)
E     File "src/schedule.py:68, in schedule__run
E       n = pythia_block__attend(kit, n, qkv, values)
E     File "src/pythia/block.py:12, in pythia_block__attend
E       n = mamba_ssd__chunk(kit, n, 2, values)
E     File "src/mamba/ssd.py:84, in mamba_ssd__chunk
E       v.tensor_scalar_mul(ys[:, part], ps[:, part], m["pm"][:, mamba_config__GO + k : mamba_config__GO + k + 1]).then_inc(s.dve)
E   Current Instruction Traceback:
E     File "test_sim_stack_unet_mamba780_pythia1b.py", line 1161, in test_tile_stack_unet_mamba780_pythia1b
E       _rtest()
E     File "test_sim_stack_unet_mamba780_pythia1b.py", line 867, in test_tile_stack_unet_mamba780_pythia1b
E       _ret = tile_stack_unet_mamba780_pythia1b_kernel(tc, ins, outs)
E     File "src/main.py:10, in tile_stack_unet_mamba780_pythia1b_kernel
E       schedule__run(kit)
E     File "src/schedule.py:68, in schedule__run
E       n = pythia_block__attend(kit, n, qkv, values)
E     File "src/pythia/block.py:13, in pythia_block__attend
E       n = pythia_attn__scores(kit, n, combined)
E     File "src/pythia/attn.py:58, in pythia_attn__scores
E       mm = pe.matmul(kit.ps[6][0:32, 256:257], m["prod"][:, e], m["onesf"][:, 0:1], start=e == 0, stop=e == 1)
E   (The other workers' errors are in this exception's `raised`, and on stderr.)
1 failed
~~~

## Finding the cause

The check answers yes: PE at attn.py line 58 and the DVE read at ssd.py line 84 meet in bank 6, quadrant 0. A cure could give chunk 2's transposes another bank. From TURNED and combine's bank 4: which banks do the pythia modules name, and which do they use after combine?

~~~text
$ grep -rnE 'psb?\[|psb\(|halves' src/pythia
src/pythia/norm.py:11:    params.turn(kit, m["prows"][0:104], kit.psb(bank)[:, 0:104]).then_inc(s.pe)
src/pythia/norm.py:13:    nc.vector.tensor_copy(m["pp"][:, 0:104], kit.psb(bank)[:, 0:104]).then_inc(s.dve)
src/pythia/norm.py:23:    raw = kit.psb(3)[:, 0:384]
src/pythia/norm.py:42:    rows = kit.ps[4][:, 0:64].rearrange("p (i k) -> p i k", i=2)
src/pythia/final.py:10:    ps = kit.ps[5][:, 0:384].rearrange("p (c t) -> p c t", c=16)
src/pythia/final.py:12:        pe.matmul(ps[:, lo:hi], m["identb"], m["xs"][:, lo % 12 : lo % 12 + hi - lo, FIRST:], start=lo == 0, stop=False)
src/pythia/final.py:15:        mm = pe.matmul(kit.ps[5][:, 0:384], m["identb"], m["GP"][:, r], start=False, stop=r == 7)
src/pythia/final.py:22:            mm = pe.transpose(kit.psb((6, 0)[half])[0:24, 128 * k : 128 * k + 128], m["fin"][:, 8 * half + k], m["identb"])
src/pythia/final.py:25:    v.tensor_copy(m["orow"][:, 0:1024], kit.psb(6)[0:24]).then_inc(s.dve)
src/pythia/final.py:27:    nc.scalar.copy(m["orow"][:, 1024:2048], kit.psb(0)[0:24]).then_inc(s.act)
src/pythia/attn.py:7:    halves = ((kit.ps[5], 0, 512), (kit.ps[6][:, 0:256], 512, 768))
src/pythia/attn.py:14:        for ps, a, b in halves:
src/pythia/attn.py:15:            pe.matmul(ps[g], m["hA"][:, t], m["pqkv"][:, t, a:b], start=t < 4, stop=t >= 12 and t % 4 != 0)
src/pythia/attn.py:16:    for ps, a, b in halves:
src/pythia/attn.py:17:        mm = pe.matmul(ps[0:32], m["ones"][0:1, 0:32], m["brow"][:, a:b], start=False, stop=True)
src/pythia/attn.py:19:    qk = kit.ps[5].rearrange("p (i e) -> p i e", i=2)
src/pythia/attn.py:30:    nc.scalar.copy(m["qkvp"][:, 2], kit.ps[6][:, 0:256]).then_inc(s.act)
src/pythia/attn.py:35:    flat, ps = m["qkvp"].rearrange("p k e -> p (k e)"), kit.ps[4][:, 0:192]
src/pythia/attn.py:39:        mm = nc.tensor.matmul(ps[:, 32 * i : 32 * i + 32], flat[:, 128 * i : 128 * i + 128], m["sel4b"], start=True, stop=True)
src/pythia/attn.py:42:    v.tensor_copy(m["qT"], ps[:, 0:64].rearrange("p (e t) -> p e t", e=2)).then_inc(s.dve)
src/pythia/attn.py:50:    pe, out = nc.tensor, kit.ps[5][:, 0:32]
src/pythia/attn.py:58:        mm = pe.matmul(kit.ps[6][0:32, 256:257], m["prod"][:, e], m["onesf"][:, 0:1], start=e == 0, stop=e == 1)
src/pythia/attn.py:65:    v.tensor_copy(m["s32"][:, FIRST:], kit.ps[5][:, FIRST:32]).then_inc(s.dve)
src/pythia/attn.py:67:    nc.tensor.transpose(kit.ps[6][0:32, 0:128], m["s32"], m["identf"]).then_inc(s.pe)
src/pythia/attn.py:69:    v.tensor_copy(m["sall"][:, 0:128], kit.ps[6][0:32, 0:128]).then_inc(s.dve)
src/pythia/attn.py:70:    v.tensor_copy(m["sall"][:, 128:129], kit.ps[6][0:32, 256:257]).then_inc(s.dve)
src/pythia/attn.py:89:    pt, new = kit.ps[6][:, 288:320], kit.ps[6][:, 320:352]
src/pythia/attn.py:100:    mix = kit.ps[5][:, 64:128]
src/pythia/ffn.py:13:            mm = pe.matmul(kit.ps[(3, 7)[i]][g], m["hM"][:, t], m["pup"][:, t, 512 * i : 512 * i + 512], start=t < 4, stop=t >= 12)
src/pythia/ffn.py:16:    nc.vector.tensor_copy(m["upS"][:, 0:512], kit.ps[3]).then_inc(s.dve)
src/pythia/ffn.py:18:    nc.scalar.copy(m["upS"][:, 512:1024], kit.ps[7]).then_inc(s.act)
src/pythia/ffn.py:22:    ps = kit.ps[1][:, 0:256]
src/pythia/ffn.py:26:        mm = nc.tensor.matmul(ps[:, 32 * k : 32 * k + 32], m["upS"][:, 128 * k : 128 * k + 128], m["sel4b"], start=True, stop=True)
src/pythia/ffn.py:38:        mm = kit.nc.tensor.matmul(kit.ps[bank][g], lhs, rhs[:, 512 * k : 512 * k + 512], start=i < 4, stop=last)
src/pythia/ffn.py:60:        (nc.scalar.copy(out, kit.ps[bank]).then_inc(s.act) if k % 2 else nc.vector.tensor_copy(out, kit.ps[bank]).then_inc(s.dve))
src/pythia/ffn.py:64:        mm = pe.matmul(kit.ps[4][:, 32 * c : 32 * c + 32], m["dsb"][:, 128 * c : 128 * c + 128], m["sel4b"], start=True, stop=True)
src/pythia/ffn.py:67:    nc.vector.tensor_copy(m["part"], kit.ps[4].rearrange("p (c t) -> p c t", c=16)[:, :, FIRST:]).then_inc(s.dve)
src/pythia/cache.py:9:        ps = kit.psb(banks[i % 2])
src/pythia/cache.py:14:            mm = nc.tensor.transpose(ps[:, 128 * k : 128 * k + 128], m["pK"][:, b, 128 * e : 128 * e + 128], m["identb"])
~~~

The diff also puts out.run for blocks 0 and 1 after the failing pair in attend, and out.py has not been read yet. This look, from the diff of src/mamba/out.py, asks whether out.run's PE waits cover the earlier DVE readers of its bank.

~~~text
$ cat -n src/mamba/out.py | sed -n '1,42p'
1	from src.common import exchange
2	from src.common.kit import ALU, AX
3	from src.common.arena import F32
4	from src.mamba.config import COLS, EPS, WO
5	from src.mamba.ssd import LANE
6	GATHERED = {2: 32, 0: 32, 1: 144}
7	ZLANE = {2: 5, 0: 6, 1: 7}
8	def run(kit, n, b, bank):
9	    nc, m, s = kit.nc, kit.m, kit.s
10	    v, pe, g = nc.vector, nc.tensor, nc.gpsimd
11	    Y, r, ps = m[f"Y{b}"], m["mrs"][:, b], kit.ps[bank][:, 0:COLS]
12	    v.wait_ge(s.recv[LANE[b]], GATHERED[b])
13	    sums = Y[:, :, 384:386].bitcast(F32).rearrange("p r one -> p (r one)")
14	    v.tensor_reduce(r[:, 0:1], sums, AX.X, ALU.add).then_inc(s.dve)
15	    v.wait_ge(s.dve, n.dve + 1)
16	    v.tensor_scalar(r[:, 0:1], r[:, 0:1], 1.0 / 3072.0, EPS, ALU.mult, ALU.add).then_inc(s.dve)
17	    g.wait_ge(s.dve, n.dve + 2)
18	    g.tensor_tensor(r[:, 1:2], r[:, 0:1], m["mhalf"], ALU.pow).then_inc(s.pool)
19	    pe.wait_ge(s.recv[LANE[b]], GATHERED[b])
20	    pe.wait_ge(s.ring[WO % 8], 16 * (WO // 8 + 1))
21	    pe.wait_ge(s.dve, n.dve)
22	    pe.wait_ge(s.act, n.act)
23	    for k in range(24):
24	        lhs = Y[:, k // 3, 128 * (k % 3) : 128 * (k % 3) + 128]
25	        mm = pe.matmul(ps, lhs, m["mwo"][:, k], start=k == 0, stop=k == 23)
26	    mm.then_inc(s.pe)
27	    v.wait_ge(s.pool, n.pool + 1)
28	    v.wait_ge(s.pe, n.pe + 1)
29	    v.scalar_tensor_tensor(m["yo"][:, b], ps, r[:, 1:2], m["xres"][:, b], ALU.mult, ALU.add).then_inc(s.dve)
30	    g.wait_ge(*((s.credit[2], 32) if b == 2 else (s.credit[3], 16)))
31	    g.wait_ge(s.dve, n.dve + 3)
32	    exchange.send(kit, ZLANE[b], m[f"Z{b}"], m["yo"][:, b])
33	    return n._replace(pe=n.pe + 1, dve=n.dve + 3, pool=n.pool + 1, sent=n.sent + 16)
34	def store(kit, b):
35	    kit.nc.sync.dma_start(out=kit.outs[1][128 * b : 128 * b + 128], in_=kit.m[f"Z{b}"].rearrange("p r c -> p (r c)"))
~~~

The list shows bank 4 read by DVE in combine (attn.py lines 42 to 43) and next written in attended (ffn.py line 64); out.py lines 21 and 22 make PE wait for the dve and act counts passed in. The chunk's opening waits cover combine's reads. This patch asks whether bank 4 for chunk 2 removes the conflict and what remains.

PsumBankConflict names the PE matmul at attn.py line 58 and the DVE read at ssd.py line 84, both in bank 6, partitions 0-31. TURNED[2] is 6, so chunk 2's DVE scalings read bank 6 after the transposes. The diff's line n = ssd.chunk(kit, n, 2, values) stands before scores, and scores gets combined, the DVE count from before the chunk. The wait of scores is s.dve 308; the wait at ssd.py line 76, nine increments later, synchronises PE through DVE instruction 317, while the read is 318. Bank 4 avoids this: its readers in combine are DVE lines 42 and 43, and chunk lines 63 and 64 make PE wait for combine's final DVE count before the new transposes. The next PE write to bank 4 in attended, ffn.py line 64, waits for a later DVE count than the chunk's scalings.

~~~diff
--- a/src/mamba/ssd.py
+++ b/src/mamba/ssd.py
@@ -4,7 +4,7 @@
 from src.mamba import proj
 from src.mamba.config import GO, ORDER
 LANE = {2: 3, 0: 4, 1: 2}
-INSIDE, BEFORE, DECAY, TURNED = (0, 5, 0), (3, None, 3), (None, (1, 2), (1, 2)), (4, 4, 6)
+INSIDE, BEFORE, DECAY, TURNED = (0, 5, 0), (3, None, 3), (None, (1, 2), (1, 2)), (4, 4, 4)
 def wide(col):
     return col.unsqueeze(2).to_broadcast([128, 6, 64])
 def heads(ap):
~~~

The bank 6 conflict between ssd.py line 84 and attn.py line 58 should disappear, and scores should still start without waiting for chunk 2's scalings. The check likely passes; the unread parts, such as done in tile_critical, leave some doubt.

~~~text
tile_stack_unet_mamba780_pythia1b.py: 36 modules, 1820 lines
Relative error of output 0 in the simulator: 3.719e-03
Relative error of output 1 in the simulator: 5.310e-03
Relative error of output 2 in the simulator: 6.142e-03
1 passed
~~~

## Why

The change moves ssd.chunk for i = 2 into src/pythia/block.py, between attn.combine and attn.scores, and hands scores the older count combined. TURNED[2] was 6, so DVE reads bank 6 at ssd.py line 84, and PE writes ps[6][0:32, 256:257] at attn.py line 58. PE waits for s.dve 308 in scores and, at ssd.py line 76, for nine increments more, 317; the read is DVE instruction 318. So the check raised PsumBankConflict on bank 6, partitions 0-31, although the bytes are disjoint. With TURNED[2] set to 4 as the one edit, the check passed.

What failed was a PE write to bank 6 whose awaited DVE counts predated a DVE read there in the same partitions; what held was a count taken after the read, as before the change, or the read placed in bank 4.

Read before the verdict: src/mamba/ssd.py:1-80, src/mamba/ssd.py:80-110, src/common/exchange.py:1-70, src/pythia/attn.py:8-87, src/pythia/ffn.py:1-70, src/pythia/plan.py:1-50, src/mamba/proj.py:8-87, docs/trainium-docs/memories/02-psum.md:183-212, src/common/kit.py:1-70, src/unet/share.py:1-50.
